# Will this change to a Trainium2 kernel pass its check?

The kernel runs 3 model parts in a row (gemma1b, dsv2, olmo1) on the 8 cores of one Trainium2 chip. It is written with Tile and Bass and kept as a source tree under src/, which a build step joins into one file. The check builds it, runs it in the instruction-level simulator with the race detector on, and compares the outputs with a reference. The source before the change passes.

## The change

~~~diff
--- a/src/common/arena.py
+++ b/src/common/arena.py
@@ -1,7 +1,7 @@
 from types import SimpleNamespace
 from concourse import mybir
 BF16, F32 = mybir.dt.bfloat16, mybir.dt.float32
-CONST, WORK, WEIGHT, END = 0, 8192, 62272, 212800
+CONST, WORK, WEIGHT, END = 0, 7936, 62016, 212800
 class Arena:
     def __init__(self, nc, stack):
         self.nc = nc
--- a/src/common/setup.py
+++ b/src/common/setup.py
@@ -4,7 +4,7 @@
 from src.common.consts import ALU, EPS, FAR, GAINS, LATER, ROWS
 from src.common import tables
 I32 = mybir.dt.int32
-AT = WEIGHT + 136320
+AT = WEIGHT + 138496
 TEMPS = {
     "grow": (AT, [128, 128], BF16),
     "key1": (AT + 256, [128, 8, 48], I32),
--- a/src/dsv2/ffn.py
+++ b/src/dsv2/ffn.py
@@ -3,14 +3,15 @@
 from src.dsv2.config import FIRST, HIDDEN_ROWS, OWN, TILES
 TILES_ROWS = list(enumerate(HIDDEN_ROWS))
 def prepare(env, m):
-    env.nc.gpsimd.memset(m.gu[:, 16 * 1368 :], 0.0)
+    for t in (m.gate, m.up):
+        env.nc.gpsimd.memset(t[:, 16 * 684 :], 0.0)
 def prepare_lower(env, m):
     env.nc.gpsimd.memset(m.down[:, 5, :], 0.0)
 def _lift(nc, s, m, banks, tiles, hid, a, z, tick=None):
     return ffn.lift(
         nc, s, banks, tiles, TILES,
-        lambda i, k: m.gu[:, 1368 * k + 128 * i : 1368 * k + 128 * i + 128],
-        lambda i, k: m.gu[:, 1368 * k + 684 + 128 * i : 1368 * k + 684 + 128 * i + 128],
+        lambda i, k: m.gate[:, 684 * k + 128 * i : 684 * k + 128 * i + 128],
+        lambda i, k: m.up[:, 684 * k + 128 * i : 684 * k + 128 * i + 128],
         lambda k: m.hall2[:, :, k, a:z],
         ACT.Silu, lambda i: m.act[:, i, :], lambda i: hid[: HIDDEN_ROWS[i], i, :], 8 * (z - a), tick,
     )
@@ -23,7 +24,7 @@
     )
 def first(env, m):
     nc, b = env.nc, env.banks
-    with env.lanes.section("dsv2.ffn", [m.hall2, m.gu, m.down, m.act, m.hida, m.hidb, m.parta, *b[:7]]) as s:
+    with env.lanes.section("dsv2.ffn", [m.hall2, m.gate, m.up, m.down, m.act, m.hida, m.hidb, m.parta, *b[:7]]) as s:
         nc.gpsimd.memset(m.hida[:, 5, :], 0.0)
         clear = s.pool.up(nc.gpsimd.memset(m.hidb[:, 5, :], 0.0))
         nc.vector.wait_ge(s.pool.sem, clear)
@@ -32,7 +33,7 @@
         _lower(nc, s, m, b[3:7], range(TILES), m.hida, m.parta, ready, 8 * FIRST)
 def lift_piece(env, m, first, last):
     nc, b = env.nc, env.banks
-    with env.lanes.section("dsv2.lift", [m.hall2, m.gu, m.act, m.hidb, *b[5 : 5 + min(3, last - first)]]) as s:
+    with env.lanes.section("dsv2.lift", [m.hall2, m.gate, m.up, m.act, m.hidb, *b[5 : 5 + min(3, last - first)]]) as s:
         _lift(nc, s, m, b[5:8], TILES_ROWS[first:last], m.hidb, FIRST, OWN)
 def lower_piece(env, m, first, last):
     nc, b = env.nc, env.banks
--- a/src/dsv2/layer.py
+++ b/src/dsv2/layer.py
@@ -11,8 +11,8 @@
         q = m.wq[:].rearrange("p k (h e) -> p k h e", h=2)[:, :, :, 128:192]
         s.pool.up(nc.gpsimd.tensor_copy(m.wqr[:].rearrange("p k (h e) -> p k h e", h=2), q))
 def lift_loads(env, m):
-    both = m.gu[:, : 16 * 1368].rearrange("p (k n) -> p k n", k=16)
-    return [[(m.gu, rows(env, "w_gate"), both[:, :, 0:684]), (m.gu, rows(env, "w_up"), both[:, :, 684:1368])]]
+    body = lambda t: t[:, : 16 * 684].rearrange("p (k n) -> p k n", k=16)
+    return [[(m.gate, rows(env, "w_gate"), body(m.gate))], columns(m.up, rows(env, "w_up"), 2, body(m.up))]
 def lower_loads(env, m):
     down = env.ins["dsv2_w_down"]
     body = down[:640, :].rearrange("(k p) n -> p k n", p=128)
--- a/src/dsv2/plan.py
+++ b/src/dsv2/plan.py
@@ -1,14 +1,15 @@
 from src.common.arena import BF16, F32, WEIGHT as W, WORK as A
 TABLE = {
-    "wkv": (W + 93312, [128, 16, 576], BF16),
-    "wq": (W + 111744, [128, 16, 384], BF16),
-    "lift": (W + 124032, [128, 4, 512], BF16),
-    "wo": (W + 128128, [128, 2, 2048], BF16),
-    "gu": (W, [128, 21984], BF16),
-    "down": (W + 43968, [128, 6, 2048], BF16),
-    "wqr": (W + 144512, [128, 16, 128], BF16),
+    "wkv": (W + 69312, [128, 16, 576], BF16),
+    "wq": (W + 87744, [128, 16, 384], BF16),
+    "wqr": (W + 100032, [128, 16, 128], BF16),
+    "lift": (W + 104128, [128, 4, 512], BF16),
+    "wo": (W + 108224, [128, 2, 2048], BF16),
+    "gate": (W + 116416, [128, 11040], BF16),
+    "up": (W, [128, 11040], BF16),
+    "down": (W + 22080, [128, 6, 2048], BF16),
     "wkr": (A + 25152, [128, 16, 128], BF16),
-    "hall": (W + 136320, [128, 8, 16, 32], BF16),
+    "hall": (W + 138496, [128, 8, 16, 32], BF16),
     "xg": (A + 13280, [128, 16, 32], F32),
     "sq": (A + 15328, [128, 16, 32], BF16),
     "lv": (A + 13280, [128, 4, 256], BF16),
@@ -25,11 +26,11 @@
     "kr": (A + 35040, [128, 2, 256], BF16),
     "v": (A + 36064, [128, 2, 256], BF16),
     "t": (A + 47008, [128, 2, 256], F32),
-    "sm": (W + 144512, [128, 4, 256], F32),
+    "sm": (W + 146688, [128, 4, 256], F32),
     "st": (A + 53888, [128, 16], F32),
-    "p": (W + 136320, [128, 4, 256], F32),
-    "pn": (W + 140416, [128, 4, 256], BF16),
-    "pt": (W + 142464, [128, 2, 2, 256], BF16),
+    "p": (W + 138496, [128, 4, 256], F32),
+    "pn": (W + 142592, [128, 4, 256], BF16),
+    "pt": (W + 144640, [128, 2, 2, 256], BF16),
     "part": (A + 37088, [128, 8, 16, 32], BF16),
     "sums": (A + 22848, [128, 8, 16, 32], BF16),
     "x1": (A + 32480, [128, 16, 32], F32),
--- a/src/gemma1b/plan.py
+++ b/src/gemma1b/plan.py
@@ -4,9 +4,9 @@
     "wv": (W + 4608, [128, 9, 256], BF16),
     "wq": (W + 9216, [128, 9, 256], BF16),
     "wo": (W + 13824, [128, 2, 1152], BF16),
-    "gate": (W + 46080, [128, 9, 864], BF16),
-    "up": (W + 61632, [128, 9, 864], BF16),
-    "down": (W + 77184, [128, 7, 1152], BF16),
+    "gate": (W + 22080, [128, 9, 864], BF16),
+    "up": (W + 37632, [128, 9, 864], BF16),
+    "down": (W + 53184, [128, 7, 1152], BF16),
     "xo": (A, [128, 1152], BF16),
     "xt": (A + 2304, [128, 9, 48], F32),
     "sq": (A + 4032, [128, 9, 48], BF16),
--- a/src/olmo1/layer.py
+++ b/src/olmo1/layer.py
@@ -1,10 +1,11 @@
 def loads(env, m):
     rows = lambda name: env.ins["olmo1_" + name].rearrange("(k p) n -> p k n", p=128)
     cache = lambda name: env.ins["olmo1_" + name].rearrange("b h s e -> s (b h) e")
+    wo = rows("w_o")
     return [[load] for load in (
         (m.k, cache("k_past")),
         (m.wq, rows("w_q")), (m.wk, rows("w_k")), (m.wv, rows("w_v")),
         (m.v, cache("v_past")),
-        (m.wo, rows("w_o")),
+        (m.wo0, wo[:, 0:8, :]), (m.wo1, wo[:, 8:16, :]),
     )]
 
--- a/src/olmo1/output.py
+++ b/src/olmo1/output.py
@@ -3,10 +3,10 @@
 from src.olmo1.config import SEQS
 def project(env, m):
     nc, lanes, c, b = env.nc, env.lanes, env.c, env.banks
-    with lanes.section("olmo.project", [m.mixall, m.wo, m.y, b[6]]) as s:
+    with lanes.section("olmo.project", [m.mixall, m.wo0, m.wo1, m.y, b[6]]) as s:
         for r in range(8):
             for h in range(2):
-                last = nc.tensor.matmul(b[6][:SEQS, :256], m.mixall[:, r, h, :], m.wo[:, 2 * r + h, :], start=r + h == 0, stop=r + h == 8)
+                last = nc.tensor.matmul(b[6][:SEQS, :256], m.mixall[:, r, h, :], (m.wo0, m.wo1)[r // 4][:, 2 * (r % 4) + h, :], start=r + h == 0, stop=r + h == 8)
         full = s.pe.up(last)
         nc.vector.wait_ge(s.pe.sem, full)
         s.dve.up(nc.vector.tensor_copy(m.y[:SEQS, :], b[6][:SEQS, :256]))
--- a/src/olmo1/plan.py
+++ b/src/olmo1/plan.py
@@ -1,11 +1,12 @@
 from src.common.arena import BF16, F32, WEIGHT as W, WORK as A
 TABLE = {
-    "k": (W + 68544, [128, 96, 128], BF16),
-    "v": (W + 93120, [128, 96, 128], BF16),
-    "wq": (W + 117696, [128, 16, 256], BF16),
-    "wk": (W + 125888, [128, 16, 256], BF16),
-    "wv": (W + 134080, [128, 16, 256], BF16),
-    "wo": (W + 142272, [128, 16, 256], BF16),
+    "k": (W + 71232, [128, 96, 128], BF16),
+    "v": (W + 46656, [128, 96, 128], BF16),
+    "wq": (W + 95808, [128, 16, 256], BF16),
+    "wk": (W + 104000, [128, 16, 256], BF16),
+    "wv": (W + 138496, [128, 16, 256], BF16),
+    "wo0": (W + 112192, [128, 8, 256], BF16),
+    "wo1": (W + 146688, [128, 8, 256], BF16),
     "mean": (A + 11520, [128, 6], F32),
     "cen": (A + 11552, [128, 16, 6], F32),
     "cg": (A + 11936, [128, 16, 6], F32),
--- a/src/schedule.py
+++ b/src/schedule.py
@@ -42,27 +42,12 @@
     t = setup.place(nc, env.arena)
     with tc.manual_schedule():
         gemma_attention(env, g, t)
-        g_ffn.lift(env, g)
-        env.stream.gate()
-        env.stream.run(g_layer.lower_loads(env, g))
-        more = d_layer.attention_loads(env, d)
-        env.stream.run(more[:3])
-        g_ffn.lower(env, g)
-        d_ffn.prepare(env, d)
-        dsv2_attention(env, d, g, more[3:])
-        with Round(tc, [d.sums[:], d.hall2[:]]) as r:
-            r.scatter(0, d.part[:])
-            g_fold.run(env, g, second=True)
-            d_attn_out.run(env, d)
-            env.stream.gate()
-            env.stream.run(d_layer.lower_loads(env, d)[1:])
-            r.gather(1, d.h[:])
-            env.stream.run(o_layer.loads(env, o)[:1])
-            o_cache.run(env, o)
-        store0 = g_output.run(env, g, outs[0])
+        more = gemma_ffn(env, g, d)
+        dsv2_attention(env, d, g, more)
+        store0 = dsv2_out(env, d, g, o, outs)
         d_ffn.first(env, d)
         env.stream.gate()
-        env.stream.run(o_layer.loads(env, o)[1:])
+        env.stream.run(o_layer.loads(env, o)[2:])
         y1, store1 = tail(env, d, o, outs)
         o_output.clear(env, o)
         on_rank0(tc, lambda: (store0(), o_output.residual(env, o, y1), store1()))
@@ -70,34 +55,42 @@
 def gemma_attention(env, g, t):
     nc, tc = env.nc, env.tc
     setup.load_first(nc, env.ins, env.c, t)
-    setup.load_rest(nc, env.ins, env.c, t)
     pid = nc.sync.partition_id()
     g_entry.load(nc, env.ins, g, pid)
     setup.load_own(nc, env.ins, env.c, t, pid)
     env.stream.run(g_layer.attention_loads(env, g))
     nc.scalar.preload_act_table_set(LOG_EXP)
-    setup.fill_first(nc, env.lanes, env.arena, env.c, t)
-    g_entry.run(env, g)
     with Round(tc, [g.hq[:], g.kvall[:], g.ysums[:], g.hall[:]]) as r:
+        setup.fill_first(nc, env.lanes, env.arena, env.c, t)
+        g_entry.run(env, g)
         r.scatter(0, g.hmine[:])
         g_keys.run(env, g)
         r.gather(1, g.kvo[:])
+        setup.load_rest(nc, env.ins, env.c, t)
+        setup.mask(nc, env.lanes, env.c, t)
         g_queries.run(env, g)
-        setup.mask(nc, env.lanes, env.c, t)
+        env.stream.gate()
+        env.stream.run(g_layer.lift_loads(env, g))
         g_scores.run(env, g)
-        env.stream.gate()
-        more = g_layer.lift_loads(env, g)
-        env.stream.run(more[:2])
         g_mix.run(env, g)
         r.scatter(2, g.yhead[:])
         g_attn_out.run(env, g)
         env.stream.gate()
-        env.stream.run(more[2:])
+        env.stream.run(g_layer.lower_loads(env, g))
         r.gather(3, g.h2[:])
         setup.fill_rest(nc, env.lanes, env.arena, env.c, t)
+def gemma_ffn(env, g, d):
+    g_ffn.lift(env, g)
+    env.stream.gate()
+    env.stream.run(d_layer.attention_loads(env, d))
+    d_ffn.prepare(env, d)
+    first, *more = d_layer.lift_loads(env, d)
+    env.stream.batch(*first)
+    g_ffn.lower(env, g)
+    return more
 def dsv2_attention(env, d, g, more):
     nc, tc = env.nc, env.tc
-    with Round(tc, [g.sumsa[:], d.hall[:], d.latall[:], g.sumsb[:]]) as r:
+    with Round(tc, [g.sumsa[:], d.hall[:], d.latall[:]]) as r:
         r.scatter(0, g.parta[:])
         d_layer.pack(env, d)
         nc.scalar.preload_act_table_set(GELU)
@@ -113,16 +106,26 @@
         nc.scalar.preload_act_table_set(GELU)
         g_ffn.lift_piece(env, g, 4, 7)
         nc.scalar.preload_act_table_set(LOG_EXP)
-        g_ffn.lower_piece(env, g, 0, 9)
-        r.scatter(3, g.partb[:])
         d_queries.run(env, d)
         env.stream.gate()
-        env.stream.run(d_layer.lift_loads(env, d))
         d_ffn.prepare_lower(env, d)
-        env.stream.run(d_layer.lower_loads(env, d)[:1])
+        env.stream.run(d_layer.lower_loads(env, d))
         d_keys.run(env, d)
     d_scores.run(env, d)
     d_mix.run(env, d)
+def dsv2_out(env, d, g, o, outs):
+    with Round(env.tc, [d.sums[:], d.hall2[:], g.sumsb[:]]) as r:
+        r.scatter(0, d.part[:])
+        env.stream.run(o_layer.loads(env, o)[:1])
+        g_ffn.lower_piece(env, g, 0, 9)
+        r.scatter(2, g.partb[:])
+        d_attn_out.run(env, d)
+        env.stream.gate()
+        env.stream.run(o_layer.loads(env, o)[1:2])
+        r.gather(1, d.h[:])
+        o_cache.run(env, o, 0, 48)
+        g_fold.run(env, g, second=True)
+    return g_output.run(env, g, outs[0])
 def tail(env, d, o, outs):
     nc, tc = env.nc, env.tc
     with Round(tc, [d.sumsa[:], o.hall[:], o.mixall[:], d.sumsb[:]]) as r:
@@ -137,13 +140,13 @@
         d_ffn.lift_piece(env, d, 2, 6)
         nc.scalar.preload_act_table_set(LOG_EXP)
         o_token.run(env, o)
-        d_ffn.lower_piece(env, d, 0, 4)
+        o_cache.run(env, o, 48, 96)
+        d_ffn.lower_piece(env, d, 0, 16)
+        r.scatter(3, d.partb[:])
         o_scores.run(env, o)
         o_mix.run(env, o)
         r.gather(2, o.mix[:])
-        d_ffn.lower_piece(env, d, 4, 16)
-        r.scatter(3, d.partb[:])
+        d_fold.run(env, d, second=True)
         o_output.project(env, o)
-        d_fold.run(env, d, second=True)
     return d_output.run(env, d, outs[1])
 
~~~

## Review

No result stands before this one. The change moves WORK and WEIGHT down by 256, re-places the dsv2, gemma1b and olmo1 tiles, and reorders loads and rounds in src/schedule.py. Which files make up the source, so that arena, stream, lanes and round code can be found?

~~~text
$ wc -l src/*
    1 src/NAME
  206 src/build.py
   22 src/common/arena.py
   38 src/common/consts.py
   11 src/common/env.py
   42 src/common/exchange.py
   46 src/common/ffn.py
   32 src/common/heads.py
   17 src/common/leave.py
   17 src/common/norms.py
   37 src/common/order.py
  115 src/common/setup.py
   14 src/common/softmax.py
   28 src/common/stream.py
   19 src/common/tables.py
   25 src/dsv2/attn_out.py
    7 src/dsv2/config.py
   18 src/dsv2/entry.py
   40 src/dsv2/ffn.py
   13 src/dsv2/fold.py
   33 src/dsv2/keys.py
   25 src/dsv2/latent.py
   20 src/dsv2/layer.py
   19 src/dsv2/mix.py
   11 src/dsv2/output.py
   46 src/dsv2/plan.py
   26 src/dsv2/queries.py
   21 src/dsv2/scores.py
   41 src/gemma1b/attn_out.py
    8 src/gemma1b/config.py
   31 src/gemma1b/entry.py
   38 src/gemma1b/ffn.py
   26 src/gemma1b/fold.py
   25 src/gemma1b/keys.py
   15 src/gemma1b/layer.py
   18 src/gemma1b/mix.py
   11 src/gemma1b/output.py
   50 src/gemma1b/plan.py
   19 src/gemma1b/queries.py
   40 src/gemma1b/scores.py
   17 src/main.py
   22 src/olmo1/cache.py
    8 src/olmo1/config.py
   24 src/olmo1/entry.py
    9 src/olmo1/layer.py
   13 src/olmo1/mix.py
   26 src/olmo1/output.py
   34 src/olmo1/plan.py
   41 src/olmo1/scores.py
   31 src/olmo1/token.py
  148 src/schedule.py
 1644 total
~~~

The listing showed src/common/order.py at 37 lines. What do sections wait on, and which semaphores do they use?

~~~text
$ cat -n src/common/order.py | sed -n '1,37p'
1	ENGINES = ("pe", "act", "dve", "pool")
2	class Line:
3	    def __init__(self, sem):
4	        self.sem, self.n = sem, 0
5	    def up(self, ins):
6	        ins.then_inc(self.sem, 1)
7	        self.n += 1
8	        return self.n
9	class Section:
10	    def __init__(self, tc, name, sems, uses):
11	        self.tc, self.name, self.uses, self.done = tc, name, list(uses), {}
12	        self.lines = {e: Line(sems[e]) for e in ENGINES}
13	        self.early = set()
14	    def __enter__(self):
15	        self.pe, self.act, self.dve, self.pool = (self.lines[e] for e in ENGINES)
16	        self.ctx = self.tc.tile_critical(name=self.name, done=self.done)
17	        self.ctx.__enter__()
18	        return self
19	    def free(self, line, count, *tensors):
20	        self.done.setdefault((line.sem, count), []).extend(t[:] for t in tensors)
21	        self.early |= {id(t) for t in tensors}
22	    def __exit__(self, *exc):
23	        if exc[0] is None:
24	            last = [t[:] for t in self.uses if id(t) not in self.early]
25	            for line in self.lines.values():
26	                if line.n:
27	                    self.done.setdefault((line.sem, line.n), []).extend(last)
28	        return self.ctx.__exit__(*exc)
29	class Lanes:
30	    RING = 4
31	    def __init__(self, tc):
32	        self.tc, self.turn = tc, 0
33	        self.sets = [{e: tc.alloc_semaphore(f"lane_{e}{i}") for e in ENGINES} for i in range(self.RING)]
34	    def section(self, name, uses):
35	        sems = self.sets[self.turn % self.RING]
36	        self.turn += 1
37	        return Section(self.tc, name, sems, uses)
~~~

Sections use ring 4. How does the arena place tiles, and does it catch overlaps?

~~~text
$ cat -n src/common/arena.py | sed -n '1,22p'
1	from types import SimpleNamespace
2	from concourse import mybir
3	BF16, F32 = mybir.dt.bfloat16, mybir.dt.float32
4	CONST, WORK, WEIGHT, END = 0, 8192, 62272, 212800
5	class Arena:
6	    def __init__(self, nc, stack):
7	        self.nc = nc
8	        self.base = -(-nc.sbuf_base // 64) * 64
9	        self.slab = stack.enter_context(nc.sbuf_tensor("arena", [128, END // 4], F32, align_bytes=64))
10	        assert nc.sbuf_base - self.base >= END, (nc.sbuf_base, self.base)
11	        self.banks = [stack.enter_context(nc.psum_tensor(f"bank{i}", [128, 512], F32)) for i in range(8)]
12	    def lay(self, prefix, table):
13	        out = {}
14	        for name, (at, shape, dtype) in table.items():
15	            size = 2 if dtype == BF16 else 4
16	            for n in shape[1:]:
17	                size *= n
18	            assert at % 32 == 0 and at + size <= END, (prefix, name, at, size)
19	            out[name] = self.nc.alloc_sbuf_tensor_at(f"{prefix}_{name}", shape, dtype, offset=self.base + at)
20	        return SimpleNamespace(**out)
21	def half(bank):
22	    return bank[:, :].bitcast(BF16)
~~~

The plan of gemma1b decides where its working tiles lie, and partb and sumsb are now written later. Where are all gemma1b tiles placed?

~~~text
$ cat -n src/gemma1b/plan.py | sed -n '1,50p'
1	from src.common.arena import BF16, F32, WEIGHT as W, WORK as A
2	TABLE = {
3	    "wk": (W, [128, 9, 256], BF16),
4	    "wv": (W + 4608, [128, 9, 256], BF16),
5	    "wq": (W + 9216, [128, 9, 256], BF16),
6	    "wo": (W + 13824, [128, 2, 1152], BF16),
7	    "gate": (W + 46080, [128, 9, 864], BF16),
8	    "up": (W + 61632, [128, 9, 864], BF16),
9	    "down": (W + 77184, [128, 7, 1152], BF16),
10	    "xo": (A, [128, 1152], BF16),
11	    "xt": (A + 2304, [128, 9, 48], F32),
12	    "sq": (A + 4032, [128, 9, 48], BF16),
13	    "xg": (A + 4896, [128, 9, 48], F32),
14	    "rs": (A + 49600, [128, 48], F32),
15	    "kprod": (A + 6624, [128, 4, 48], F32),
16	    "ksq": (A + 7392, [128, 2, 48], BF16),
17	    "krs": (A + 7584, [128, 48], F32),
18	    "kvo": (A + 7776, [128, 4, 48], BF16),
19	    "kvall": (A + 8160, [128, 8, 4, 48], BF16),
20	    "hmine": (A + 11232, [128, 8, 9, 24], BF16),
21	    "hq": (A + 39712, [128, 8, 9, 24], BF16),
22	    "vt": (A + 47008, [128, 2, 384], BF16),
23	    "v": (A + 43168, [128, 3, 256], BF16),
24	    "qprod": (A + 15168, [128, 4, 192], F32),
25	    "qsq": (A + 18240, [128, 2, 192], BF16),
26	    "qrs": (A + 19008, [128, 192], F32),
27	    "qt": (A + 19776, [128, 2, 192], BF16),
28	    "sm": (A + 20544, [128, 2, 384], F32),
29	    "p": (A + 23616, [128, 2, 384], F32),
30	    "pn": (A + 26688, [128, 2, 384], BF16),
31	    "pt": (A + 28224, [128, 3, 192], BF16),
32	    "st": (A + 29376, [128, 16], F32),
33	    "mix": (A + 29440, [128, 2, 192], BF16),
34	    "yhead": (A + 15168, [128, 8, 9, 24], BF16),
35	    "ysums": (A + 49792, [128, 8, 9, 24], BF16),
36	    "t": (A + 30208, [128, 9, 48], F32),
37	    "h2": (A + 31936, [128, 9, 48], BF16),
38	    "x1": (A + 45280, [128, 9, 48], F32),
39	    "hall": (A + 32800, [128, 8, 9, 48], BF16),
40	    "act": (A, [128, 3, 256], F32),
41	    "hida": (A + 3072, [128, 7, 256], BF16),
42	    "hidb": (A + 39712, [128, 7, 128], BF16),
43	    "parta": (A + 6912, [128, 8, 9, 32], BF16),
44	    "partb": (A + 41504, [128, 8, 9, 16], BF16),
45	    "sumsa": (A + 20544, [128, 8, 9, 32], BF16),
46	    "sumsb": (A + 49792, [128, 8, 9, 16], BF16),
47	    "fold": (A + 11520, [128, 9, 32], F32),
48	    "fsq": (A + 12672, [128, 9, 32], BF16),
49	    "nat": (A + 47008, [128, 1152], BF16),
50	}
~~~

The plan of dsv2 decides which dsv2 tiles share bytes with gemma1b tiles in the new order. Where are all dsv2 tiles placed, including those the diff leaves?

~~~text
$ cat -n src/dsv2/plan.py | sed -n '1,46p'
1	from src.common.arena import BF16, F32, WEIGHT as W, WORK as A
2	TABLE = {
3	    "wkv": (W + 93312, [128, 16, 576], BF16),
4	    "wq": (W + 111744, [128, 16, 384], BF16),
5	    "lift": (W + 124032, [128, 4, 512], BF16),
6	    "wo": (W + 128128, [128, 2, 2048], BF16),
7	    "gu": (W, [128, 21984], BF16),
8	    "down": (W + 43968, [128, 6, 2048], BF16),
9	    "wqr": (W + 144512, [128, 16, 128], BF16),
10	    "wkr": (A + 25152, [128, 16, 128], BF16),
11	    "hall": (W + 136320, [128, 8, 16, 32], BF16),
12	    "xg": (A + 13280, [128, 16, 32], F32),
13	    "sq": (A + 15328, [128, 16, 32], BF16),
14	    "lv": (A + 13280, [128, 4, 256], BF16),
15	    "h": (A + 16352, [128, 16, 32], BF16),
16	    "rs": (A + 17376, [128, 32], F32),
17	    "lat": (A + 17504, [128, 5, 32], BF16),
18	    "latg": (A + 17824, [128, 4, 32], F32),
19	    "lsq": (A + 18336, [128, 4, 32], BF16),
20	    "lrs": (A + 18592, [128, 32], F32),
21	    "mix": (A + 18720, [128, 2, 256], BF16),
22	    "latall": (A + 29920, [128, 8, 5, 32], BF16),
23	    "q": (A + 32480, [128, 3, 256], BF16),
24	    "kn": (A + 34016, [128, 2, 256], BF16),
25	    "kr": (A + 35040, [128, 2, 256], BF16),
26	    "v": (A + 36064, [128, 2, 256], BF16),
27	    "t": (A + 47008, [128, 2, 256], F32),
28	    "sm": (W + 144512, [128, 4, 256], F32),
29	    "st": (A + 53888, [128, 16], F32),
30	    "p": (W + 136320, [128, 4, 256], F32),
31	    "pn": (W + 140416, [128, 4, 256], BF16),
32	    "pt": (W + 142464, [128, 2, 2, 256], BF16),
33	    "part": (A + 37088, [128, 8, 16, 32], BF16),
34	    "sums": (A + 22848, [128, 8, 16, 32], BF16),
35	    "x1": (A + 32480, [128, 16, 32], F32),
36	    "hall2": (A + 3328, [128, 8, 16, 32], BF16),
37	    "act": (A + 34560, [128, 3, 208], F32),
38	    "hida": (A + 19744, [128, 6, 48], BF16),
39	    "hidb": (A + 20736, [128, 6, 208], BF16),
40	    "parta": (A + 23232, [128, 8, 16, 6], BF16),
41	    "sumsa": (A + 24768, [128, 8, 16, 6], BF16),
42	    "partb": (A + 37920, [128, 8, 16, 26], BF16),
43	    "sumsb": (A + 44576, [128, 8, 16, 26], BF16),
44	    "y1t": (A + 51232, [128, 16, 32], BF16),
45	    "nat": (A + 26304, [128, 2048], BF16),
46	}
~~~

In src/dsv2/plan.py d.part covers A+37088 to A+45280, which includes g.hidb (A+39712 to A+41504) and g.partb (A+41504 to A+43808). What does gemma's lower_piece, now later, read and write?

~~~text
$ cat -n src/gemma1b/ffn.py | sed -n '1,38p'
1	from src.common import ffn
2	from src.common.consts import ACT, GELU, LOG_EXP
3	from src.gemma1b.config import FIRST, HIDDEN_TILES, OWN, TILES
4	TILES_ROWS = [(i, rows) for i, (_, rows) in enumerate(HIDDEN_TILES)]
5	AT = [at for at, _ in HIDDEN_TILES]
6	ROWS = [rows for _, rows in HIDDEN_TILES]
7	def _lift(nc, s, m, banks, tiles, hid, a, z, tick=None):
8	    return ffn.lift(
9	        nc, s, banks, tiles, TILES,
10	        lambda i, k: m.gate[:, k, AT[i] : AT[i] + ROWS[i]],
11	        lambda i, k: m.up[:, k, AT[i] : AT[i] + ROWS[i]],
12	        lambda k: m.hall[:, :, k, a:z],
13	        ACT.Gelu_apprx_tanh, lambda i: m.act[:, i, :], lambda i: hid[: ROWS[i], i, :], 8 * (z - a), tick,
14	    )
15	def _lower(nc, s, m, banks, outs, hid, part, ready, columns):
16	    ffn.lower(
17	        nc, s, banks, outs, len(ROWS),
18	        lambda n, k: m.down[: ROWS[k], k, 128 * n : 128 * n + 128],
19	        lambda k: hid[: ROWS[k], k, :], ready,
20	        lambda n: part[:, :, n, :], columns, lambda bank: bank.rearrange("p (c t) -> p c t", c=8),
21	    )
22	def lift(env, m):
23	    nc, lanes, b = env.nc, env.lanes, env.banks
24	    with lanes.section("gemma.lift", [m.hall, m.gate, m.up, m.act, m.hida, *b[:3]]) as s:
25	        _lift(nc, s, m, b[0:3], TILES_ROWS, m.hida, 0, FIRST, env.stream.tick)
26	        nc.scalar.preload_act_table_set(LOG_EXP)
27	def lower(env, m):
28	    nc, lanes, b = env.nc, env.lanes, env.banks
29	    with lanes.section("gemma.lower", [m.hida, m.down, m.parta, *b[3:7]]) as s:
30	        _lower(nc, s, m, b[3:7], range(TILES), m.hida, m.parta, (), 8 * FIRST)
31	def lift_piece(env, m, first, last):
32	    nc, lanes, b = env.nc, env.lanes, env.banks
33	    with lanes.section("gemma.lift", [m.hall, m.gate, m.up, m.act, m.hidb, *b[: min(3, last - first)]]) as s:
34	        _lift(nc, s, m, b[0:3], TILES_ROWS[first:last], m.hidb, FIRST, OWN)
35	def lower_piece(env, m, first, last):
36	    nc, lanes, b = env.nc, env.lanes, env.banks
37	    with lanes.section("gemma.lower", [m.hidb, m.down, m.partb, *b[3 : 3 + min(3, last - first)]]) as s:
38	        _lower(nc, s, m, b[3:6], range(first, last), m.hidb, m.partb, (), 8 * (OWN - FIRST))
~~~

The change scatters d.part before gemma's lower_piece, so the writer of d.part decides whether g.hidb survives. Does src/dsv2/mix.py write part, and on which engines and banks?

~~~text
$ cat -n src/dsv2/mix.py | sed -n '1,19p'
1	from src.common import ffn
2	from src.dsv2.config import TILES
3	def run(env, m):
4	    nc, lanes, c, b = env.nc, env.lanes, env.c, env.banks
5	    with lanes.section("dsv2.mix", [m.v, m.pt, m.mix, m.wo, m.part, *b[:6]]) as s:
6	        pe, dve = s.pe, s.dve
7	        ready = []
8	        for h in range(2):
9	            for k in range(2):
10	                last = nc.tensor.matmul(b[h][:, :256], m.v[:, k, 128 * h : 128 * h + 128], m.pt[:, h, k, :], start=k == 0, stop=k == 1)
11	            full = pe.up(last)
12	            nc.vector.wait_ge(pe.sem, full)
13	            ready.append(dve.up(nc.vector.tensor_copy(m.mix[:, h, :], b[h][:, :256])))
14	        ffn.lower(
15	            nc, s, b[2:6], range(TILES), 2,
16	            lambda n, k: m.wo[:, k, 128 * n : 128 * n + 128],
17	            lambda k: m.mix[:, k, :], ready,
18	            lambda n: m.part[:, :, n, :], 256, lambda bank: bank.rearrange("p (c t) -> p c t", c=8),
19	        )
~~~

mix.py 18 makes d.part the output of d_mix (line 5 lists it among the uses), before the moved gemma.lower section (ffn.py 37-38) reads g.hidb: hidb A+39712..41504 (7*128*2 bytes) lies inside part A+37088..45280. src/common/ffn.py holds the lift and lower helpers that the gemma and dsv2 pieces call. Which waits, ticks and banks do they use?

~~~text
$ cat -n src/common/ffn.py | sed -n '1,46p'
1	from src.common.consts import ALU
2	def lift(nc, s, banks, tiles, depth, gate, up, moving, act_fn, act, hidden, columns, tick=None):
3	    pe, sc, dve = s.pe, s.act, s.dve
4	    ring, counts = len(banks), []
5	    for i, (m, rows) in enumerate(tiles):
6	        bank = banks[i % ring]
7	        if i >= ring:
8	            nc.tensor.wait_ge(dve.sem, counts[i - ring])
9	        for at, w in ((0, gate), (256, up)):
10	            for k in range(depth):
11	                last = nc.tensor.matmul(bank[: w(m, k).shape[-1], at : at + columns], w(m, k), moving(k), start=k == 0, stop=k == depth - 1)
12	                if tick and i + at + k == 0:
13	                    tick()
14	        full = pe.up(last)
15	        nc.scalar.wait_ge(pe.sem, full)
16	        if i >= ring:
17	            nc.scalar.wait_ge(dve.sem, counts[i - ring])
18	        lit = sc.up(nc.scalar.activation(act(i % ring)[:rows, :columns], bank[:rows, :columns], act_fn))
19	        nc.vector.wait_ge(sc.sem, lit)
20	        counts.append(dve.up(nc.vector.tensor_tensor(hidden(m), act(i % ring)[:rows, :columns], bank[:rows, 256 : 256 + columns], ALU.mult)))
21	    return counts
22	def lower(nc, s, banks, outs, depth, down, hidden, ready, out, columns, view):
23	    pe, sc, dve = s.pe, s.act, s.dve
24	    ring, freed = len(banks), []
25	    for i, n in enumerate(outs):
26	        bank = banks[i % ring]
27	        if i >= ring:
28	            line, count = freed[i - ring]
29	            nc.tensor.wait_ge(line.sem, count)
30	        for k in range(depth):
31	            if i == 0 and ready:
32	                nc.tensor.wait_ge(dve.sem, ready[k])
33	            last = nc.tensor.matmul(bank[:, :columns], down(n, k), hidden(k), start=k == 0, stop=k == depth - 1)
34	        full = pe.up(last)
35	        if i % 2:
36	            nc.vector.wait_ge(pe.sem, full)
37	            freed.append((dve, dve.up(nc.vector.tensor_copy(out(n), view(bank[:, :columns])))))
38	        else:
39	            nc.scalar.wait_ge(pe.sem, full)
40	            freed.append((sc, sc.up(nc.scalar.copy(out(n), view(bank[:, :columns])))))
41	def fold(nc, pe, ident, bank, parts, columns, tick=None):
42	    for r in range(8):
43	        last = nc.tensor.matmul(bank[:, :columns], ident[:, :], parts(r), start=r == 0, stop=r == 7)
44	        if tick and r == 0:
45	            tick()
46	    return pe.up(last)
~~~

Where do the docs describe tile_critical, done counts, semaphore reuse and reads of memory that another tensor has written?

~~~text
$ grep -rnE 'tile_critical|done=|another tensor|manual_schedule|alloc_sbuf_tensor_at|overwritten' docs
(library or docs, not printed)
~~~

The docs grep pointed to docs/trainium-docs/programming-models/02-tile.md. In what order does Tile place aliased sections, and does it wait or refuse when a semaphore of done= is reused?

~~~text
$ cat -n docs/trainium-docs/programming-models/02-tile.md | sed -n '135,182p'
(library or docs, not printed)
~~~

Which lib lines tell the simulator whose bytes a read may see?

~~~text
$ grep -rnE '(uninit|stale|other tensor|another tensor|different tensor|last written by|written through|owner).*(read|SBUF|sbuf|tensor)' lib/concourse
(library or docs, not printed)
~~~

The lib grep pointed to lib/concourse/bass_interp_rust.pyi 453-465: a read check concerning the tensor that last wrote the bytes. What exactly does the check demand of a read?

~~~text
$ cat -n lib/concourse/bass_interp_rust.pyi | sed -n '440,475p'
(library or docs, not printed)
~~~

The pyi lines say a read whose bytes another tensor wrote last raises by default. Does the check stop there?

## Verdict

1. The change moves gemma's lower_piece (0, 9) and its partb scatter from dsv2_attention to dsv2_out, after d_mix.
2. Before, lower_piece read g.hidb ahead of d_mix, so the tile was dead when d.part was written.
3. g.hidb: A+39712, 7*128*2 = 1792 bytes, to A+41504 (src/gemma1b/plan.py 42). d.part: A+37088, 8*16*32*2 = 8192 bytes, to A+45280 (src/dsv2/plan.py 33). The diff leaves both.
4. dsv2/mix.py 14-18 writes all tiles of d.part over g.hidb. Where alloc_sbuf_tensor_at put two tensors on shared bytes under different names, Tile, outside a section's body and at its edges, orders their uses as if both were one tensor with overlapping uses (docs 02-tile.md 154), so gemma1b/ffn.py 37-38, through common/ffn.py 33, then reads hidb bytes last written through d.part. That is ordered, hence no race; bass_interp_rust.pyi 461-463 says such a read raises by default.
5. g.partb (A+41504 to A+43808) also lies in d.part, whose scatter reads it; Tile's alias order likely makes that write wait.
6. Closed: weights end at W+150784, which is 212800 (END, arena.py 4 and 18).
7. Open but light: the ring of lane semaphores (order.py 30); cross-core barriers, and o_token and gemma keys bodies, were not read.
8. The risk that weighs most is step 4, and it fires as a bad read.

Forecast: bad read.

## The check

~~~text
tile_stack_gemma1b_dsv2_olmo1.py: 49 modules, 1495 lines
E   concourse.bass_interp.WorkerFailure: Worker process crashed during simulation: 1 (exit code 1), 2 (exit code 1), 3 (exit code 1), 4 (exit code 1), 5 (exit code 1), 6 (exit code 1), 7 (exit code 1), 8 (exit code 1)
E   Worker 1 raised RuntimeError: Attempt to read data for sbuf tensor timed_kernel/gemma_hidb_151 (id: 64) accessed memory that's potentially conflicting with
E     - timed_kernel/dsv2_part_190 (debug: Some(OpDebugInfo(OpDebugInfoData { op_name: None, tensorizer_id: None, filename: Some("tile_stack_gemma1b_dsv2_olmo1.py"), lineno: Some(22), bass_funcname: Some("common_arena__Arena.lay"), kernel_name: Some("test_tile_stack_gemma1b_dsv2_olmo1:timed_kernel"), 
E    [len(self.mem_ids) = 157]
E   caused by RuntimeError: in instruction I-1662: OpDebugInfo(OpDebugInfoData { op_name: None, tensorizer_id: None, filename: Some("tile_stack_gemma1b_dsv2_olmo1.py"), lineno: Some(228), bass_funcname: Some("common_ffn__lower"), kernel_name: Some("test_tile_stack_gemma1b_dsv2_olmo1:timed_kernel"), 
E   (The other workers' errors are in this exception's `raised`, and on stderr.)
1 failed
~~~

## Finding the cause

The message confirms a read of gemma_hidb over bytes written through dsv2_part, raised in common_ffn lower on worker 1. A free place for hidb needs 1792 bytes that stay untouched from lift_piece to lower_piece. Which tiles of all plans lie at A+45000 and above?

~~~text
$ grep -rnE 'A \+ (4[5-9]|5[0-9])[0-9]{3}\b' src
src/olmo1/plan.py:30:    "mixall": (A + 52256, [128, 8, 2, 48], BF16),
src/gemma1b/plan.py:14:    "rs": (A + 49600, [128, 48], F32),
src/gemma1b/plan.py:22:    "vt": (A + 47008, [128, 2, 384], BF16),
src/gemma1b/plan.py:35:    "ysums": (A + 49792, [128, 8, 9, 24], BF16),
src/gemma1b/plan.py:38:    "x1": (A + 45280, [128, 9, 48], F32),
src/gemma1b/plan.py:46:    "sumsb": (A + 49792, [128, 8, 9, 16], BF16),
src/gemma1b/plan.py:49:    "nat": (A + 47008, [128, 1152], BF16),
src/dsv2/plan.py:28:    "t": (A + 47008, [128, 2, 256], F32),
src/dsv2/plan.py:30:    "st": (A + 53888, [128, 16], F32),
src/dsv2/plan.py:45:    "y1t": (A + 51232, [128, 16, 32], BF16),
~~~

g.hidb at A+52096 would need ysums to be dead first and mixall and y1t to come later. Which lines of src use ysums, mixall, y1t and st, so that their times can be placed?

~~~text
$ grep -rnE 'ysums|mixall|y1t|\bm\.st\b' src
src/olmo1/output.py:6:    with lanes.section("olmo.project", [m.mixall, m.wo0, m.wo1, m.y, b[6]]) as s:
src/olmo1/output.py:9:                last = nc.tensor.matmul(b[6][:SEQS, :256], m.mixall[:, r, h, :], (m.wo0, m.wo1)[r // 4][:, 2 * (r % 4) + h, :], start=r + h == 0, stop=r + h == 8)
src/olmo1/plan.py:30:    "mixall": (A + 52256, [128, 8, 2, 48], BF16),
src/olmo1/scores.py:7:    uses = [m.k, m.qr, m.s, m.st, m.p, m.pn, m.pt, m.new, c.ident, c.ident32, b[0], b[1], b[2], b[3], b[4]]
src/olmo1/scores.py:17:        st = lambda i: m.st[:PAIRS, i : i + 1]
src/gemma1b/plan.py:35:    "ysums": (A + 49792, [128, 8, 9, 24], BF16),
src/gemma1b/scores.py:7:    uses = [m.qt, m.kvall, m.vt, m.v, m.sm, m.p, m.pn, m.pt, m.st, c.mask1, c.ident, *b[:5]]
src/gemma1b/scores.py:20:            st = m.st[:ROWS, 4 * g : 4 * g + 4]
src/gemma1b/attn_out.py:6:    uses = [m.ysums, c.ident, m.sq, m.xg, m.rs, m.t, m.xt, m.x1, m.h2, c.ones, c.gain, c.eps, b[6], b[7], b[5]]
src/gemma1b/attn_out.py:12:                last = nc.tensor.matmul(b[6][:, at : at + TURN * TILES], c.ident[:, :], m.ysums[:, 2 * h + i, :, :], start=h == 0, stop=h == HEADS - 1)
src/schedule.py:63:    with Round(tc, [g.hq[:], g.kvall[:], g.ysums[:], g.hall[:]]) as r:
src/schedule.py:131:    with Round(tc, [d.sumsa[:], o.hall[:], o.mixall[:], d.sumsb[:]]) as r:
src/schedule.py:137:        o_entry.run(env, o, d.y1t)
src/dsv2/output.py:7:    with lanes.section("dsv2.rows", [m.y1t, c.ident, m.nat, b[4], b[5]]) as s:
src/dsv2/output.py:8:        leave.rows(nc, s, b[4:6], c.ident, lambda k: m.y1t[:, k, :], OWN, TILES, m.nat)
src/dsv2/plan.py:45:    "y1t": (A + 51232, [128, 16, 32], BF16),
src/dsv2/fold.py:9:    with lanes.section("dsv2.fold", [sums, m.x1, m.y1t, c.ident, b[7]]) as s:
src/dsv2/fold.py:13:        s.dve.up(nc.vector.tensor_tensor(m.y1t[:, :, a:z], y, m.x1[:, :, a:z], ALU.add))
src/dsv2/scores.py:5:    with lanes.section("dsv2.scores", [m.q, m.kn, m.kr, m.sm, m.p, m.pn, m.pt, m.st, c.mask2, c.ident, *b[:6]]) as s:
src/dsv2/scores.py:14:            done = softmax.rows(nc, s, b[i][:, :256], c.mask2[:, i % 2, :], m.sm[:, i, :], m.p[:, i, :], m.pn[:, i, :], m.st[:, 4 * i : 4 * i + 4], full[i])
~~~

d.part's send and the write of g.partb (A+41504 to A+43808) remain on shared bytes. In which order do the rounds of the changed source call scatter of d.part, lower_piece and scatter of partb?

~~~text
$ cat -n src/schedule.py | sed -n '82,152p'
82	def gemma_ffn(env, g, d):
83	    g_ffn.lift(env, g)
84	    env.stream.gate()
85	    env.stream.run(d_layer.attention_loads(env, d))
86	    d_ffn.prepare(env, d)
87	    first, *more = d_layer.lift_loads(env, d)
88	    env.stream.batch(*first)
89	    g_ffn.lower(env, g)
90	    return more
91	def dsv2_attention(env, d, g, more):
92	    nc, tc = env.nc, env.tc
93	    with Round(tc, [g.sumsa[:], d.hall[:], d.latall[:]]) as r:
94	        r.scatter(0, g.parta[:])
95	        d_layer.pack(env, d)
96	        nc.scalar.preload_act_table_set(GELU)
97	        g_ffn.lift_piece(env, g, 0, 4)
98	        nc.scalar.preload_act_table_set(LOG_EXP)
99	        g_fold.run(env, g, second=False)
100	        env.stream.gate()
101	        env.stream.run(more)
102	        d_entry.run(env, d)
103	        r.gather(1, d.h[:])
104	        d_latent.run(env, d)
105	        r.gather(2, d.lat[:])
106	        nc.scalar.preload_act_table_set(GELU)
107	        g_ffn.lift_piece(env, g, 4, 7)
108	        nc.scalar.preload_act_table_set(LOG_EXP)
109	        d_queries.run(env, d)
110	        env.stream.gate()
111	        d_ffn.prepare_lower(env, d)
112	        env.stream.run(d_layer.lower_loads(env, d))
113	        d_keys.run(env, d)
114	    d_scores.run(env, d)
115	    d_mix.run(env, d)
116	def dsv2_out(env, d, g, o, outs):
117	    with Round(env.tc, [d.sums[:], d.hall2[:], g.sumsb[:]]) as r:
118	        r.scatter(0, d.part[:])
119	        env.stream.run(o_layer.loads(env, o)[:1])
120	        g_ffn.lower_piece(env, g, 0, 9)
121	        r.scatter(2, g.partb[:])
122	        d_attn_out.run(env, d)
123	        env.stream.gate()
124	        env.stream.run(o_layer.loads(env, o)[1:2])
125	        r.gather(1, d.h[:])
126	        o_cache.run(env, o, 0, 48)
127	        g_fold.run(env, g, second=True)
128	    return g_output.run(env, g, outs[0])
129	def tail(env, d, o, outs):
130	    nc, tc = env.nc, env.tc
131	    with Round(tc, [d.sumsa[:], o.hall[:], o.mixall[:], d.sumsb[:]]) as r:
132	        r.scatter(0, d.parta[:])
133	        nc.scalar.preload_act_table_set(SILU)
134	        d_ffn.lift_piece(env, d, 0, 2)
135	        nc.scalar.preload_act_table_set(LOG_EXP)
136	        d_fold.run(env, d, second=False)
137	        o_entry.run(env, o, d.y1t)
138	        r.gather(1, o.h[:])
139	        nc.scalar.preload_act_table_set(SILU)
140	        d_ffn.lift_piece(env, d, 2, 6)
141	        nc.scalar.preload_act_table_set(LOG_EXP)
142	        o_token.run(env, o)
143	        o_cache.run(env, o, 48, 96)
144	        d_ffn.lower_piece(env, d, 0, 16)
145	        r.scatter(3, d.partb[:])
146	        o_scores.run(env, o)
147	        o_mix.run(env, o)
148	        r.gather(2, o.mix[:])
149	        d_fold.run(env, d, second=True)
150	        o_output.project(env, o)
151	    return d_output.run(env, d, outs[1])
~~~

Whether the local read of a send holds back a later alias write decides if g.partb may stay inside d.part. Which lines of lib/concourse/tile.py describe the local side of a send?

~~~text
$ grep -rnE 'local_sem|source.*(read|sent)|until the send' lib/concourse/tile.py
(library or docs, not printed)
~~~

The grep pointed to lib/concourse/tile.py 738-743 and 1122 on when a send frees its source; schedule.py 118-121 sends d.part, then writes partb within it. Does Tile hold that write until the source has been read?

~~~text
$ cat -n lib/concourse/tile.py | sed -n '728,760p'
(library or docs, not printed)
~~~

The grep also pointed to line 1122 of lib/concourse/tile.py. Which semaphore releases the source of a broadcast that names no local_sem?

~~~text
$ cat -n lib/concourse/tile.py | sed -n '1108,1135p'
(library or docs, not printed)
~~~

tile.py 1119-1123 showed that, where local_sem names none, Tile assigns a completion semaphore that frees the source of remote_dma, and says the broadcast is ordered alike, so partb's write likely waits for d.part's send. The listing shows A+52096 to A+53888 clear of tiles from lift_piece to lower_piece. Does moving g.hidb there pass?

The message names gemma_hidb, read in common_ffn lower, over bytes last written through dsv2_part. g.hidb lies at A+39712 to A+41504 (7*128*2 bytes), inside d.part, A+37088 to A+45280 (8*16*32*2 bytes). The two lift_piece sections fill hidb in dsv2_attention (src/schedule.py 97 and 107); d_mix (line 115) then writes d.part over it, and gemma's lower_piece reads hidb at line 120. Before the change lower_piece stood ahead of d_queries, so hidb was dead by then. The change set it off by moving lower_piece into dsv2_out without moving hidb. At A+52096 the 1792 bytes end at d.st (A+53888) and begin where g.sumsb ends; g.ysums is consumed earlier in g_attn_out, and d.y1t and o.mixall belong to the later tail.

~~~diff
--- a/src/gemma1b/plan.py
+++ b/src/gemma1b/plan.py
@@ -39,7 +39,7 @@
     "hall": (A + 32800, [128, 8, 9, 48], BF16),
     "act": (A, [128, 3, 256], F32),
     "hida": (A + 3072, [128, 7, 256], BF16),
-    "hidb": (A + 39712, [128, 7, 128], BF16),
+    "hidb": (A + 52096, [128, 7, 128], BF16),
     "parta": (A + 6912, [128, 8, 9, 32], BF16),
     "partb": (A + 41504, [128, 8, 9, 16], BF16),
     "sumsa": (A + 20544, [128, 8, 9, 32], BF16),
~~~

The check likely passes: hidb keeps its bytes until lower_piece has read them. The partb write still shares bytes with d.part and likely waits for that send. The remaining risk is a later hazard that the first failure hid, such as a semaphore or bank order in the reordered rounds.

~~~text
tile_stack_gemma1b_dsv2_olmo1.py: 49 modules, 1495 lines
Relative error of output 0 in the simulator: 5.047e-03
Relative error of output 1 in the simulator: 6.667e-03
Relative error of output 2 in the simulator: 7.552e-03
1 passed
~~~

## Why

The change moved gemma's lower_piece in src/schedule.py from dsv2_attention into dsv2_out, behind d_mix, but left g.hidb at A+39712 to A+41504, inside d.part at A+37088 to A+45280. The lift_piece sections filled hidb, d_mix wrote d.part over it, and lower_piece then read hidb. The failed run named gemma_hidb, dsv2_part and common_ffn__lower. Moving hidb alone to A+52096, with the changed order kept, gave a passing run, which bears the mechanism out. g.partb stayed inside d.part's bytes in that run, so that overlap did not make the check fail.

In these runs lower_piece failed where d_mix wrote d.part over hidb between lift_piece and lower_piece, and held where lower_piece came before d_mix or hidb lay outside d.part.

Read before the verdict: src/common/order.py:1-37, src/common/arena.py:1-22, src/gemma1b/plan.py:1-50, src/dsv2/plan.py:1-46, src/gemma1b/ffn.py:1-38, src/dsv2/mix.py:1-19, src/common/ffn.py:1-46, docs/trainium-docs/programming-models/02-tile.md:135-182, lib/concourse/bass_interp_rust.pyi:440-475.
